# Will this change to a Trainium2 kernel pass its check?

The kernel runs 3 model parts in a row (sdxl, openelm, qwen317) on the 8 cores of one Trainium2 chip. It is written with Tile and Bass and kept as a source tree under src/, which a build step joins into one file. The check builds it, runs it in the instruction-level simulator with the race detector on, and compares the outputs with a reference. The source before the change passes.

## The change

~~~diff
--- a/src/common/consts.py
+++ b/src/common/consts.py
@@ -1,23 +1,27 @@
 from src.common.arena import F32, BF16
 from src.common.kernel import Alu
-VECTORS = {}
-ROWS = 0
-for _name, _n in (("sdxl_g_a", 10), ("sdxl_b_a", 10), ("sdxl_g_c", 10), ("sdxl_b_c", 10), ("sdxl_g_m", 10), ("sdxl_b_m", 10),
-                  ("sdxl_b_gate", 5), ("sdxl_b_up", 5), ("openelm_g_a", 12), ("openelm_g_m", 12), ("qwen317_g_m", 16)):
-    VECTORS[_name] = (ROWS, _n)
-    ROWS += _n
+GROUPS = ((("sdxl_g_a", 10), ("sdxl_b_a", 10)),
+          (("sdxl_g_c", 10), ("sdxl_b_c", 10), ("sdxl_g_m", 10), ("sdxl_b_m", 10), ("sdxl_b_gate", 5), ("sdxl_b_up", 5),
+           ("openelm_g_a", 12), ("openelm_g_m", 12), ("qwen317_g_m", 16)))
+VECTORS, ROWS = {}, [0, 0]
+for _g, _names in enumerate(GROUPS):
+    for _name, _n in _names:
+        VECTORS[_name] = (_g, ROWS[_g], _n)
+        ROWS[_g] += _n
 REGIONS = [
     ("ident", 130048, [128, 128], BF16, "setup", "end"),
     ("pair2", 130560, [128, 128], F32, "setup", "end"),
     ("pair4", 131072, [128, 128], F32, "setup", "end"),
-    ("vecs", 131584, [128, 128], F32, "s_self", "end"),
-    ("vstage", 132096, [128, 128], BF16, "setup", "s_self"),
+    ("vecs0", 131584, [128, 20], F32, "s_self", "s_self"),
+    ("vecs1", 131680, [128, 90], F32, "s_rows", "end"),
+    ("vstage0", 132096, [128, 128], BF16, "setup", "s_self"),
+    ("vstage1", 206720, [128, 128], BF16, "setup", "s_rows"),
     ("epsc", 211904, [128, 2], F32, "setup", "end"),
     ("identf", 211968, [128, 128], F32, "setup", "end"),
 ]
 def make(k):
     t, pool = k.t, k.pool
-    identf, pair2, pair4 = t["identf"], t["pair2"], t["pair4"]
+    identf = t["identf"]
     k.eps = {}
     for i, e in enumerate((1e-5, 1e-6)):
         k.eps[e] = t["epsc"][:, i:i + 1]
@@ -38,23 +42,25 @@
     pool.tensor_copy(t["permE"][:, :].rearrange("p (q m t) -> p q m t", q=4, m=2), identf[:, :].rearrange("p (m q t) -> p q m t", m=2, q=4))
     pool.memset(t["permQ"][:, :], 0.0)
     pool.tensor_copy(t["permQ"][:, :].rearrange("p (q m t) -> p q m t", q=4, m=2)[:, :, 0], identf[:, 0:64].rearrange("p (q t) -> p q t", q=4))
-def small_loads(k):
-    out = []
-    for name, (row, n) in VECTORS.items():
+def small_loads(k, group):
+    out, stage = [], k.t[f"vstage{group}"]
+    for name, (g, row, n) in VECTORS.items():
+        if g != group:
+            continue
         src = k.ins[name].rearrange("(k p) -> k p", p=128)
         if name.startswith("openelm"):
             src = k.ins[name].rearrange("(q j p) -> j q p", p=128, j=3)
-        out.append((k.t["vstage"], k.t["vstage"][row:row + n, :], src))
+        out.append((stage, stage[row:row + n, :], src))
     return out
-def turn_vectors(s):
-    t, n = s.k.t, ROWS
-    ps = s.k.pair[3][:, 1, :].bitcast(BF16)
-    m = s.pe.did(s.pe.eng.transpose(ps[:, 0:n], t["vstage"][0:n, :], t["ident"][0:n, 0:n]))
+def turn_vectors(s, group, bank):
+    t, n = s.k.t, ROWS[group]
+    ps = bank.bitcast(BF16)
+    m = s.pe.did(s.pe.eng.transpose(ps[:, 0:n], t[f"vstage{group}"][0:n, :], t["ident"][0:n, 0:n]))
     def copy():
         s.dve.wait(s.pe, m)
-        return s.dve.did(s.dve.eng.tensor_copy(t["vecs"][:, 0:n], ps[:, 0:n]))
+        return s.dve.did(s.dve.eng.tensor_copy(t[f"vecs{group}"][:, 0:n], ps[:, 0:n]))
     return copy
 def vec(k, name, i=0, n=1):
-    row, _ = VECTORS[name]
-    return k.t["vecs"][:, row + i:row + i + n]
+    group, row, _ = VECTORS[name]
+    return k.t[f"vecs{group}"][:, row + i:row + i + n]
 
--- a/src/common/setup.py
+++ b/src/common/setup.py
@@ -1,21 +1,23 @@
 import concourse.bass as bass
 from src.common import consts
-def small_loads(k):
+def own_rows(k):
     t, ins, pid = k.t, k.ins, k.pid
-    out = consts.small_loads(k)
-    own = lambda ap, pattern, **n: ap.rearrange(pattern, **n)[bass.ds(pid, 1)]
+    out = []
     for c in range(2):
         for h in range(2):
             p0 = 64 * c + 32 * h
             out.append((t["xr"], t["xr"][p0:p0 + 32, :], ins["sdxl_x"][bass.ds(pid * 32 + 256 * h, 32), 640 * c:640 * c + 640]))
-        for i, n in enumerate(("sdxl_b_o", "sdxl_b_co", "sdxl_b_down")):
+    for i, n in enumerate(("sdxl_b_o", "sdxl_b_co", "sdxl_b_down")):
+        for c in range(2):
             out.append((t["bias3"], t["bias3"][64 * c:64 * c + 64, i, :], ins[n][640 * c:640 * c + 640].unsqueeze(0).broadcast_to([64, 640])))
     return out
+def burst(k, name, eng, loads):
+    sem = k.tc.alloc_semaphore(name)
+    tensors = {id(t): t for t, _, _ in loads}
+    with k.tc.tile_critical(name=name, done={(sem, 16 * len(loads)): [t[:] for t in tensors.values()]}):
+        for _, part, source in loads:
+            eng.dma_start(out=part, in_=source).then_inc(sem, 16)
 def load(k, more):
-    loads = small_loads(k) + more
-    sem = k.tc.alloc_semaphore("small")
-    tensors = {id(t): t for t, _, _ in loads}
-    with k.tc.tile_critical(name="small", done={(sem, 16 * len(loads)): [t[:] for t in tensors.values()]}):
-        for _, part, source in loads:
-            k.act.dma_start(out=part, in_=source).then_inc(sem, 16)
+    burst(k, "small_act", k.act, consts.small_loads(k, 0))
+    burst(k, "small_pool", k.pool, own_rows(k) + consts.small_loads(k, 1) + more)
 
--- a/src/common/stream.py
+++ b/src/common/stream.py
@@ -5,11 +5,11 @@
     def __init__(self, k, loads):
         self.k, self.loads, self.i = k, loads, 0
         self.sems = [k.tc.alloc_semaphore(f"stream{i}") for i in range(RING)]
-    def go(self, *steps, hold=None):
+    def go(self, *steps, hold=()):
         k, done, counts = self.k, {}, [0] * RING
         with k.tc.tile_critical(name="stream_" + steps[0], done=done):
-            if hold is not None:
-                k.sp.keepalive_nop([k.sp.lower_ap(k.t[hold][:])])
+            for name in hold:
+                k.sp.keepalive_nop([k.sp.lower_ap(k.t[name][:])])
             for step in steps:
                 for tensor, part, source in self.loads[step]:
                     r = self.i % RING
@@ -19,6 +19,5 @@
                     counts[r] += 16
                     done.setdefault((self.sems[r], counts[r]), []).append(tensor[:])
                     self.i += 1
-            if hold is not None:
-                done[self.sems[r], counts[r]].append(k.t[hold][:])
+            done[self.sems[r], counts[r]].extend(k.t[name][:] for name in hold)
 
--- a/src/main.py
+++ b/src/main.py
@@ -5,7 +5,6 @@
 from src.openelm import attn as e_attn, ffn as e_ffn, hand_over, loads as e_loads, plan as e_plan, qkv as e_qkv, tables
 from src.qwen317 import ffn as q_ffn, intake as q_intake, loads as q_loads, plan as q_plan
 from src.sdxl import attn, cross_kv, ffn, intake, ln1, loads as s_loads, plan as s_plan, rows
-from src.common.exchange import all_gather
 STEPS = ["setup", "s_self", "s_ckv", "s_mix", "s_rows", "s_ag", "s_ffn", "s_rs", "e_in", "e_kv", "e_attn", "e_ag", "e_ffn", "e_rs",
          "q_in", "q_ag", "q_ffn", "q_rs", "q_sum", "end"]
 ALL8, FOUR = ("core_a", "core_b", "hbm"), ("core_a", "core_b")
@@ -26,29 +25,33 @@
     setup.load(k, tables.small_loads(k))
     consts.make(k)
     k.pool.memset(t["mixS"][:], 0.0)
+    intake.run(k)
+    consts.make_more(k)
+    tables.make(k)
     with section(k, "self") as s:
         attn.run(s, ln1.run(s))
     attn.exchange(k)
-    intake.run(k)
-    consts.make_more(k)
-    tables.make(k)
     cross_kv.run(k)
     cross_kv.exchange(k)
-    stream.go("wcq", "wco", "up", hold="mixR")
+    stream.go("wcq", "wco", "gate", hold=["mixR", "ckR", "cvR"])
     rows.run(k)
-    all_gather(k, [(t["h3R"][:], t["h3S"][:].rearrange("p k n -> p (k n)"))])
-    stream.go("down", "e_qkv", "e_wo", hold="h3R")
+    ffn.gather(k)
+    stream.go("up", "down", "e_qkv", "e_wo", hold=["h3R"])
     ffn.run(k)
     ffn.exchange(k)
     hand_over.run(k)
     e_qkv.exchange(k)
     hand_over.copy_out(k)
-    stream.go("e_up", "e_down", hold="kvR")
+    stream.go("e_up", "e_down", hold=["kvR", "y0R"])
     e_attn.run(k)
+    e_ffn.gather(k)
+    stream.go("q_up", "q_down", hold=["e_hR"])
     e_ffn.run(k)
-    stream.go("q_up", "q_down", hold="e_rsR")
+    e_ffn.exchange(k)
     q_intake.run(k)
+    q_ffn.gather(k)
     q_ffn.run(k)
+    q_ffn.exchange(k)
     q_intake.copy_out(k)
     q_ffn.finish(k)
 
--- a/src/openelm/attn.py
+++ b/src/openelm/attn.py
@@ -60,5 +60,5 @@
         s.ready(s.dve, d, t["e_hS"])
         s.finished(s.pe, *(t[x] for x in ("e_qT", "kvR", "ident", "identf", "pair4", "e_mask", "e_v", "e_P", "e_PT", "e_mT", "e_wo", "resid", "e_xn", "ste")), *k.pair)
         s.finished(s.act, *(t[x] for x in ("e_P", "e_PT", "e_mT", "e_xn", "ste", "epsc")), *k.pair)
-        s.finished(s.dve, *(t[x] for x in ("e_v", "e_P", "e_xn", "ste", "vecs", "resid")), *k.pair)
+        s.finished(s.dve, *(t[x] for x in ("e_v", "e_P", "e_xn", "ste", "vecs1", "resid")), *k.pair)
 
--- a/src/openelm/ffn.py
+++ b/src/openelm/ffn.py
@@ -41,7 +41,6 @@
         s.ready(dve, dve.n, src)
 def run(k):
     t = k.t
-    all_gather(k, [(t["e_hR"][:], t["e_hS"][:].rearrange("p k n -> p (k n)"))])
     with section(k, "openelm_ffn") as s:
         s.act.eng.preload_act_table(Act.Silu)
         banks = Banks(s)
@@ -49,6 +48,11 @@
         s.finished(s.pe, t["e_hR"], t["e_wg"], t["e_wu"], t["e_wdn"], t["e_hid"])
         s.finished(s.act, t["e_sil"], *k.pair)
         s.finished(s.dve, t["e_sil"], t["e_hid"], *k.pair)
+def gather(k):
+    t = k.t
+    all_gather(k, [(t["e_hR"][:], t["e_hS"][:].rearrange("p k n -> p (k n)"))])
+def exchange(k):
+    t = k.t
     scatter_sums(k, t["e_rsR"], [t["e_rsS0"], t["e_rsS1"]], 4)
 def finish(s):
     t, pe, dve = s.k.t, s.pe, s.dve
--- a/src/openelm/hand_over.py
+++ b/src/openelm/hand_over.py
@@ -15,7 +15,7 @@
         qkv.turn(s, qkv.rotate(s, n))
         s.finished(s.pe, *(t[x] for x in ("rsR", "identf", "ident", "permS", "pair4", "resid", "y0", "e_hT", "e_wqkv", "e_rot", "e_xn", "ste")), *k.pair)
         s.finished(s.act, *(t[x] for x in ("e_xn", "ste", "epsc", "e_q5")), *k.pair)
-        s.finished(s.dve, *(t[x] for x in ("e_xn", "ste", "vecs", "e_hT", "resid", "e_q5", "e_rot", "e_sq", "e_tmp", "e_tab", "e_qT")), *k.pair)
+        s.finished(s.dve, *(t[x] for x in ("e_xn", "ste", "vecs1", "e_hT", "resid", "e_q5", "e_rot", "e_sq", "e_tmp", "e_tab", "e_qT")), *k.pair)
         s.finished(s.pool, *(t[x] for x in ("e_q5", "e_tmp", "e_tab")))
 def copy_out(k):
     t = k.t
--- a/src/qwen317/ffn.py
+++ b/src/qwen317/ffn.py
@@ -51,15 +51,19 @@
         lane, out = (dve, act)[n % 2], t[f"q_rsS{n}"]
         lane.wait(pe, c)
         s.ready(lane, lane.did(lane.eng.tensor_copy(out[:], ps) if lane is dve else lane.eng.copy(out[:], ps)), out)
+def gather(k):
+    t = k.t
+    all_gather(k, [(t["q_hR"][:], t["q_hS"][:].rearrange("p a n -> p (a n)"))])
 def run(k):
     t = k.t
-    all_gather(k, [(t["q_hR"][:], t["q_hS"][:].rearrange("p a n -> p (a n)"))])
     with section(k, "qwen_ffn") as s:
         s.act.eng.preload_act_table(Act.Silu)
         down(s, up(s, gains(s)))
         s.finished(s.pe, t["q_hT"], t["q_wg"], t["q_wu"], t["q_hn"], t["q_hid"], t["q_wdn"], t["ident"])
-        s.finished(s.act, t["q_hR"], t["q_hT"], t["vecs"], t["q_sil"], *k.pair)
-        s.finished(s.dve, t["q_hR"], t["q_hT"], t["vecs"], t["q_sil"], t["q_hn"], t["q_hid"], *k.pair)
+        s.finished(s.act, t["q_hR"], t["q_hT"], t["vecs1"], t["q_sil"], *k.pair)
+        s.finished(s.dve, t["q_hR"], t["q_hT"], t["vecs1"], t["q_sil"], t["q_hn"], t["q_hid"], *k.pair)
+def exchange(k):
+    t = k.t
     rows = lambda n: t["q_rsR"][16 * n:16 * n + 16]
     send(k, [(rows(n), t[f"q_rsS{n}"][:], "rearrange", "R (S t) f -> S t R f", {}) for n in range(4)], [t["q_rsR"][:]])
 def finish(k):
--- a/src/sdxl/attn.py
+++ b/src/sdxl/attn.py
@@ -93,8 +93,8 @@
     heads.turn(9)
     heads.mix(4)
     s.finished(s.pe, *(t[n] for n in ("s_wq", "s_wk", "s_wv", "hT", "qT", "kT", "v", "PT", "ident")), k.pair[1], k.pair[2], k.pair[3])
-    s.finished(s.act, *(t[n] for n in ("qT", "v", "P", "PT", "mixS", "hT", "junk", "st1", "st2", "vecs", "epsc", "x1", "x3")), *k.pair)
-    s.finished(s.dve, *(t[n] for n in ("kT", "v", "P", "PT", "hT", "st1", "st2", "vecs", "x0", "x1", "x2", "x3", "xn0", "xn1", "xn2", "xn3")), *k.pair)
+    s.finished(s.act, *(t[n] for n in ("qT", "v", "P", "PT", "mixS", "hT", "junk", "st1", "st2", "vecs0", "epsc", "x1", "x3")), *k.pair)
+    s.finished(s.dve, *(t[n] for n in ("kT", "v", "P", "PT", "hT", "st1", "st2", "vecs0", "x0", "x1", "x2", "x3", "xn0", "xn1", "xn2", "xn3")), *k.pair)
 def exchange(k):
     t = k.t
     send(k, [(t["mixR"][:].rearrange("p s (r u) -> p s r u", r=8), t["mixS"][:], "rearrange", "R p S s u -> S p s R u", {})], [t["mixR"][:]])
--- a/src/sdxl/ffn.py
+++ b/src/sdxl/ffn.py
@@ -1,29 +1,35 @@
 from src.common.banks import Banks
 from src.common.consts import vec
-from src.common.exchange import scatter_sums
+from src.common.exchange import all_gather, scatter_sums
 from src.common.kernel import Act, Alu
 from src.common.order import section
 def up(s, banks):
     t, pe, act, dve = s.k.t, s.pe, s.act, s.dve
     h3 = t["h3R"][:].rearrange("p r (k m t) -> p k m r t", k=10, m=4)
-    done = []
-    for i in range(5):
-        counts, taken = [], [banks.take(), banks.take()]
-        for (_, ps), w in zip(taken, (t["s_wg"], t["s_wu"])):
-            for kk in range(10):
-                inst = pe.eng.matmul(ps, w[:, kk, 128 * i:128 * i + 128], h3[:, kk], start=kk == 0, stop=kk == 9)
-            counts.append(pe.did(inst))
-        (gq, gp), (uq, up_) = taken
-        gel = t["gel"][:, i % 2, :]
-        act.wait(pe, counts[0])
+    gates, ups, done = {}, {}, []
+    def product(out, w, i):
+        q, ps = banks.take()
+        for kk in range(10):
+            inst = pe.eng.matmul(ps, w[:, kk, 128 * i:128 * i + 128], h3[:, kk], start=kk == 0, stop=kk == 9)
+        out[i] = q, ps, pe.did(inst)
+    def hidden(i):
+        (gq, gp, g), (uq, up_, u), gel = gates[i], ups[i], t["gel"][:, i % 2, :]
+        act.wait(pe, g)
         if i > 1:
             act.wait(dve, done[i - 2])
         a = act.did(act.eng.activation(gel, gp, Act.Gelu_apprx_tanh, bias=vec(s.k, "sdxl_b_gate", i)))
         banks.read(gq, act, a)
-        dve.wait(pe, counts[1])
+        dve.wait(pe, u)
         dve.wait(act, a)
         done.append(dve.did(dve.eng.scalar_tensor_tensor(out=t["hid"][:, i, :], in0=up_, scalar=vec(s.k, "sdxl_b_up", i), in1=gel, op0=Alu.add, op1=Alu.mult)))
         banks.read(uq, dve, done[i])
+    for i in range(3):
+        product(gates, t["s_wg"], i)
+    for i in range(5):
+        product(ups, t["s_wu"], i)
+        hidden(i)
+        if i + 3 < 5:
+            product(gates, t["s_wg"], i + 3)
     return done
 def down(s, banks, hid):
     t, pe, act, dve = s.k.t, s.pe, s.act, s.dve
@@ -50,8 +56,11 @@
         hid = up(s, banks)
         down(s, banks, hid)
         s.finished(s.pe, t["h3R"], t["s_wg"], t["s_wu"], t["s_wdn"], t["hid"])
-        s.finished(s.act, t["gel"], t["vecs"], *k.pair)
-        s.finished(s.dve, t["gel"], t["hid"], t["vecs"], *k.pair)
+        s.finished(s.act, t["gel"], t["vecs1"], *k.pair)
+        s.finished(s.dve, t["gel"], t["hid"], t["vecs1"], *k.pair)
+def gather(k):
+    t = k.t
+    all_gather(k, [(t["h3R"][:], t["h3S"][:].rearrange("p k n -> p (k n)"))])
 def exchange(k):
     scatter_sums(k, k.t["rsR"], [k.t[f"rsS{m}"] for m in range(4)], 2)
 def finish(s):
--- a/src/sdxl/ln1.py
+++ b/src/sdxl/ln1.py
@@ -51,7 +51,7 @@
 def run(s):
     n, normed = {}, {}
     s.act.eng.preload_act_table_set("natural_log_exp_and_others")
-    copy = turn_vectors(s)
+    copy = turn_vectors(s, 0, s.k.pair[3][:, 1, :])
     n[0] = stats_dve(s, 0)
     n[1] = stats_act(s, 1)
     n[2] = stats_dve(s, 2)
@@ -63,6 +63,6 @@
     normed[2] = normalize(s, 2, n[2])
     normed[3] = normalize(s, 3, n[3])
     second = turn(s, 1, normed)
-    s.finished(s.pe, *(s.k.t[f"xn{j}"] for j in range(4)), s.k.t["ident"], s.k.t["vstage"])
+    s.finished(s.pe, *(s.k.t[f"xn{j}"] for j in range(4)), s.k.t["ident"], s.k.t["vstage0"])
     return first, second
 
--- a/src/sdxl/loads.py
+++ b/src/sdxl/loads.py
@@ -16,7 +16,9 @@
     for n in ("cq", "co"):
         w = tiles(ins["sdxl_w_" + n])
         out["w" + n] = [(t["s_w" + n], t["s_w" + n][:, 5 * i:5 * i + 5, :], w[:, 5 * i:5 * i + 5, :]) for i in range(2)]
-    out["up"] = [(t["s_wg"], t["s_wg"][:], tiles(ins["sdxl_w_gate"])), (t["s_wu"], t["s_wu"][:], tiles(ins["sdxl_w_up"]))]
+    for n in ("gate", "up"):
+        dst, w = t["s_w" + n[0]], tiles(ins["sdxl_w_" + n])
+        out[n] = [(dst, dst[:, 5 * i:5 * i + 5, :], w[:, 5 * i:5 * i + 5, :]) for i in range(2)]
     out["down"] = [(t["s_wdn"], t["s_wdn"][:], tiles(ins["sdxl_w_down"]))]
     return out
 
--- a/src/sdxl/plan.py
+++ b/src/sdxl/plan.py
@@ -35,7 +35,7 @@
     ("xr", 204800, [128, 640], BF16, "setup", "s_ckv"),
     ("mem", 111360, [128, 2048], BF16, "setup", "s_ckv"),
     ("memT", 115456, [128, 16, 128], BF16, "s_ckv", "s_ckv"),
-    ("ckvS", 206080, [128, 320], BF16, "s_ckv", "s_ckv"),
+    ("ckvS", 146432, [128, 320], BF16, "s_ckv", "s_ckv"),
     ("ckT", 147456, [128, 10, 128], BF16, "s_rows", "s_rows"),
     ("c_xn", 150016, [128, 640], BF16, "s_rows", "s_rows"),
     ("h2T", 151296, [128, 10, 64], BF16, "s_rows", "s_rows"),
--- a/src/sdxl/rows.py
+++ b/src/sdxl/rows.py
@@ -1,3 +1,4 @@
+from src.common.consts import turn_vectors
 from src.common.fold import halves, layer_norm, project, turn
 from src.common.kernel import Alu
 from src.common.order import section
@@ -11,8 +12,11 @@
         parts = lambda i: 64 if i % 3 == 2 else 128
         n = project(s, k.pair[0], lambda i: t["mixR"][0:parts(i), i % 3, 64 * (i // 3):64 * (i // 3) + 64],
                     lambda i: t["s_wo"][0:parts(i), i, :], range(12), resid=t["resid"])
+        copy = turn_vectors(s, 1, k.pair[3][:, 1, :])
         n = layer_norm(s, k.pair[0], n, t["c_xn"], t["stl"], k.pair[1][:, 0, :])
+        copied = copy()
         kept = keep(s, k.pair[0], 1)
+        s.dve.wait(s.dve, copied)
         n = turn(s, t["c_xn"], n, t["h2T"], k.pair[1][:, 1, :], "sdxl_g_c", "sdxl_b_c")
         keys = cross_kv.turn_keys(s, k.pair[3])
         q = cross.queries(s, n, keys)
@@ -24,7 +28,7 @@
         n = turn(s, t["f_xn"], n, t["h3S"], k.pair[1][:, 1, :], "sdxl_g_m", "sdxl_b_m")
         s.ready(s.dve, n, t["h3S"])
         s.finished(s.pe, *(t[x] for x in ("mixR", "s_wo", "resid", "identf", "ident", "pair2", "h2T", "s_wcq", "s_wco", "ckR", "cq", "cqT", "ckT",
-                                          "cvR", "cP", "cPT", "cmT", "c_xn", "f_xn", "stl")), *k.pair)
+                                          "cvR", "cP", "cPT", "cmT", "c_xn", "f_xn", "stl", "vstage1")), *k.pair)
         s.finished(s.act, *(t[x] for x in ("cq", "stl", "epsc", "stc", "cP", "cPT", "cmT")))
-        s.finished(s.dve, *(t[x] for x in ("resid", "bias3", "vecs", "h2T", "cq", "cqT", "ckT", "stc", "stl", "cP", "cPT", "cmT", "c_xn", "f_xn")), *k.pair)
+        s.finished(s.dve, *(t[x] for x in ("resid", "bias3", "vecs1", "h2T", "cq", "cqT", "ckT", "stc", "stl", "cP", "cPT", "cmT", "c_xn", "f_xn")), *k.pair)
 
~~~

## Review

The change splits vecs and vstage in two, moves small loads onto two queues, moves gathers and stream loads, and moves ckvS. Which bytes does src/sdxl/plan.py give to ckvS and its new neighbours?

~~~text
$ cat -n src/sdxl/plan.py | sed -n '1,54p'
1	from src.common.arena import F32, BF16
2	REGIONS = [
3	    ("s_wq", 0, [128, 10, 320], BF16, "setup", "s_self"),
4	    ("s_wk", 6400, [128, 10, 320], BF16, "setup", "s_self"),
5	    ("s_wv", 12800, [128, 10, 320], BF16, "setup", "s_self"),
6	    ("s_wckv", 19200, [128, 2, 16, 160], BF16, "setup", "s_ckv"),
7	    ("s_wo", 29440, [128, 12, 1280], BF16, "setup", "s_rows"),
8	    ("s_wcq", 60160, [128, 10, 1280], BF16, "setup", "s_rows"),
9	    ("s_wco", 85760, [128, 10, 1280], BF16, "setup", "s_rows"),
10	    ("s_wg", 0, [128, 10, 640], BF16, "s_mix", "s_ffn"),
11	    ("s_wu", 12800, [128, 10, 640], BF16, "s_mix", "s_ffn"),
12	    ("s_wdn", 111360, [128, 5, 1280], BF16, "s_ag", "s_ffn"),
13	    ("permS", 130304, [128, 128], BF16, "setup", "e_in"),
14	    ("stl", 132352, [128, 20], F32, "s_rows", "s_rows"),
15	    ("resid", 133376, [128, 640], F32, "setup", "end"),
16	    ("bias3", 135936, [128, 3, 640], BF16, "setup", "s_rows"),
17	    ("mixR", 139776, [128, 3, 256], BF16, "s_ckv", "s_rows"),
18	    ("ckR", 141312, [128, 8, 160], BF16, "s_ckv", "s_rows"),
19	    ("cvR", 143872, [128, 8, 160], BF16, "s_ckv", "s_rows"),
20	    ("h3R", 146432, [128, 8, 640], BF16, "s_ag", "s_ffn"),
21	    ("rsR", 156672, [128, 8, 640], BF16, "s_rs", "e_in"),
22	    ("y0R", 166912, [128, 8, 640], BF16, "e_kv", "q_in"),
23	    *((f"x{j}", 156672 + 2560 * j, [128, 1280], BF16, "setup", "s_self") for j in range(4)),
24	    *((f"xn{j}", 166912 + 2560 * j, [128, 1280], BF16, "s_self", "s_self") for j in range(4)),
25	    ("junk", 146432, [128, 1280], BF16, "s_self", "s_self"),
26	    ("st1", 132608, [128, 64], F32, "s_self", "s_self"),
27	    ("st2", 132864, [128, 30], F32, "s_self", "s_self"),
28	    ("hT", 177152, [128, 10, 512], BF16, "s_self", "s_self"),
29	    ("qT", 187392, [128, 3, 256], BF16, "s_self", "s_self"),
30	    ("kT", 188928, [128, 3, 512], BF16, "s_self", "s_self"),
31	    ("v", 192000, [128, 4, 320], BF16, "s_self", "s_self"),
32	    ("P", 194560, [128, 4, 512], BF16, "s_self", "s_self"),
33	    ("PT", 198656, [128, 2, 4, 256], BF16, "s_self", "s_self"),
34	    ("mixS", 202752, [128, 8, 3, 32], BF16, "setup", "s_ckv"),
35	    ("xr", 204800, [128, 640], BF16, "setup", "s_ckv"),
36	    ("mem", 111360, [128, 2048], BF16, "setup", "s_ckv"),
37	    ("memT", 115456, [128, 16, 128], BF16, "s_ckv", "s_ckv"),
38	    ("ckvS", 206080, [128, 320], BF16, "s_ckv", "s_ckv"),
39	    ("ckT", 147456, [128, 10, 128], BF16, "s_rows", "s_rows"),
40	    ("c_xn", 150016, [128, 640], BF16, "s_rows", "s_rows"),
41	    ("h2T", 151296, [128, 10, 64], BF16, "s_rows", "s_rows"),
42	    ("cq", 152576, [128, 640], BF16, "s_rows", "s_rows"),
43	    ("cqT", 153856, [128, 10, 64], BF16, "s_rows", "s_rows"),
44	    ("cmT", 155136, [128, 10, 64], BF16, "s_rows", "s_rows"),
45	    ("cP", 194560, [128, 10, 128], BF16, "s_rows", "s_rows"),
46	    ("cPT", 197120, [128, 10, 128], BF16, "s_rows", "s_rows"),
47	    ("stc", 132864, [128, 32], F32, "s_rows", "s_rows"),
48	    ("f_xn", 177152, [128, 640], BF16, "s_rows", "s_rows"),
49	    ("h3S", 178432, [128, 10, 64], BF16, "s_rows", "s_ag"),
50	    ("hid", 187392, [128, 5, 512], BF16, "s_ffn", "s_ffn"),
51	    ("gel", 192512, [128, 2, 512], BF16, "s_ffn", "s_ffn"),
52	    *((f"rsS{m}", 194560 + 2560 * m, [128, 1280], BF16, "s_ffn", "s_rs") for m in range(4)),
53	    ("y0", 204800, [128, 640], BF16, "e_in", "e_kv"),
54	]
~~~

src/sdxl/plan.py line 25 puts junk at 146432 until s_self and line 20 puts h3R there from s_ag, so the new ckvS, 640 bytes long, fits between in steps. How does src/common/arena.py turn regions into tiles and enforce overlaps?

~~~text
$ cat -n src/common/arena.py | sed -n '1,27p'
1	from concourse import mybir
2	F32, BF16 = mybir.dt.float32, mybir.dt.bfloat16
3	SLAB = 212480
4	SIZE = {F32: 4, BF16: 2}
5	class Arena:
6	    def __init__(self, nc, steps):
7	        self.nc, self.steps, self.regions, self.at = nc, steps, [], {}
8	        slab = nc.alloc_sbuf_tensor("arena", [128, SLAB // 4], F32)
9	        self.base = nc.lookup_mloc(slab).addr
10	        self.pair = [nc.alloc_psum_tensor(f"pair{i}", [128, 2, 512], F32) for i in range(4)]
11	    def place(self, name, offset, shape, dtype, first, last):
12	        size = SIZE[dtype]
13	        for n in shape[1:]:
14	            size *= n
15	        a, b = self.steps.index(first), self.steps.index(last)
16	        assert a <= b and name not in self.at, f"{name}: {first} comes after {last}, or a name used twice"
17	        assert offset % 32 == 0 and offset + size <= SLAB, f"{name}: [{offset}, {offset + size}) does not fit"
18	        for other, lo, hi, c, d in self.regions:
19	            clash = offset < hi and lo < offset + size and a <= d and c <= b
20	            assert not clash, f"{name} and {other} share bytes while both are live"
21	        self.regions.append((name, offset, offset + size, a, b))
22	        self.at[name] = self.nc.alloc_sbuf_tensor_at(name, list(shape), dtype, offset=self.base + offset)
23	    def place_all(self, table):
24	        for row in table:
25	            self.place(*row)
26	    def __getitem__(self, name):
27	        return self.at[name]
~~~

arena.py lines 18 to 20 assert that regions sharing bytes are disjoint in steps and line 22 allocates at a fixed address. What do section, ready, finished and wait in src/common/order.py guard?

~~~text
$ cat -n src/common/order.py | sed -n '1,36p'
1	from contextlib import contextmanager
2	class Lane:
3	    def __init__(self, name, eng, sem):
4	        self.name, self.eng, self.sem = name, eng, sem
5	        self.start()
6	    def start(self):
7	        self.n, self.seen = 0, {}
8	    def did(self, inst):
9	        inst.then_inc(self.sem, 1)
10	        self.n += 1
11	        return self.n
12	    def wait(self, lane, n=None):
13	        n = lane.n if n is None else n
14	        if self.seen.get(lane.name, 0) < n:
15	            self.eng.wait_ge(lane.sem, n)
16	            self.seen[lane.name] = n
17	class Section:
18	    def __init__(self, k, done):
19	        self.k, self.done, self.last = k, done, []
20	        self.pe, self.act, self.dve, self.pool = (k.lanes[n] for n in ("pe", "act", "dve", "pool"))
21	        for lane in k.lanes.values():
22	            lane.start()
23	    def ready(self, lane, n, *tensors):
24	        self.done.setdefault((lane.sem, n), []).extend(t[:] for t in tensors)
25	    def finished(self, lane, *tensors):
26	        self.last.append((lane, tensors))
27	    def close(self):
28	        for lane, tensors in self.last:
29	            self.ready(lane, lane.n, *tensors)
30	@contextmanager
31	def section(k, name):
32	    done = {}
33	    with k.tc.tile_critical(name=name, done=done):
34	        s = Section(k, done)
35	        yield s
36	        s.close()
~~~

order.py lines 23 to 29 record tensors per semaphore count, those given to finished at the lane's last count of the section, and lines 12 to 16 skip waits already seen. Hazards now: q_up loaded before e_ffn.run, pair[3] in rows. Which bytes and steps does src/qwen317/plan.py give the weights?

~~~text
$ cat -n src/qwen317/plan.py | sed -n '1,18p'
1	from src.common.arena import F32, BF16
2	REGIONS = [
3	    ("q_wg", 0, [128, 16, 768], BF16, "e_ag", "q_ffn"),
4	    ("q_wu", 24576, [128, 16, 768], BF16, "e_ag", "q_ffn"),
5	    ("q_wdn", 105472, [128, 6, 2048], BF16, "e_ag", "q_ffn"),
6	    ("permQ", 211136, [128, 128], BF16, "setup", "q_sum"),
7	    ("q_hR", 152576, [128, 8, 192], BF16, "q_ag", "q_ffn"),
8	    ("q_rsR", 156672, [64, 8, 512], BF16, "q_rs", "q_sum"),
9	    ("y2R", 166912, [128, 8, 512], BF16, "end", "end"),
10	    ("q_xn", 177152, [128, 512], BF16, "q_in", "q_in"),
11	    ("q_hS", 178176, [128, 12, 16], BF16, "q_in", "q_ag"),
12	    ("q_hT", 179200, [128, 16, 128], BF16, "q_ffn", "q_ffn"),
13	    ("q_sil", 183296, [128, 2, 384], BF16, "q_ffn", "q_ffn"),
14	    ("q_hn", 184832, [128, 768], BF16, "q_ffn", "q_ffn"),
15	    ("q_hid", 187392, [128, 6, 128], BF16, "q_ffn", "q_ffn"),
16	    *((f"q_rsS{n}", 194560 + 1024 * n, [128, 512], BF16, "q_ffn", "q_rs") for n in range(4)),
17	    ("y2", 201728, [128, 512], BF16, "q_sum", "end"),
18	]
~~~

Which tensors of src/openelm/plan.py lie on the bytes of the qwen317 weights, and until which step?

~~~text
$ cat -n src/openelm/plan.py | sed -n '1,37p'
1	from src.common.arena import F32, BF16
2	REGIONS = [
3	    ("e_wqkv", 25600, [128, 12, 1152], BF16, "s_ag", "e_in"),
4	    ("e_wo", 53248, [128, 6, 1536], BF16, "s_ag", "e_attn"),
5	    ("e_wg", 71680, [128, 12, 448], BF16, "e_kv", "e_ffn"),
6	    ("e_wu", 82432, [128, 12, 448], BF16, "e_kv", "e_ffn"),
7	    ("e_wdn", 93184, [112, 4, 1536], BF16, "e_kv", "e_ffn"),
8	    ("e_tab", 207360, [96, 4, 5, 32], F32, "s_ckv", "e_in"),
9	    ("e_mask", 209920, [128, 256], BF16, "s_ckv", "e_attn"),
10	    ("permE", 210432, [128, 128], BF16, "setup", "q_in"),
11	    ("e_cs", 210688, [96, 2, 32], BF16, "setup", "s_ckv"),
12	    ("e_g", 210816, [96, 2, 64], BF16, "setup", "s_ckv"),
13	    ("e_iq", 211072, [128, 1], F32, "setup", "s_ckv"),
14	    ("e_ik", 201728, [128, 256], F32, "s_ckv", "s_ckv"),
15	    ("kvR", 139776, [128, 3, 256], BF16, "e_kv", "e_attn"),
16	    ("e_hR", 146432, [128, 8, 384], BF16, "e_ag", "e_ffn"),
17	    ("e_rsR", 156672, [128, 8, 384], BF16, "e_rs", "q_in"),
18	    ("y1R", 166912, [128, 8, 384], BF16, "q_ag", "q_sum"),
19	    ("ste", 132352, [128, 32], F32, "e_in", "q_in"),
20	    ("e_xn", 177152, [128, 384], BF16, "e_in", "e_attn"),
21	    ("e_hT", 178176, [128, 12, 32], BF16, "e_in", "e_in"),
22	    ("e_q5", 179200, [96, 5, 64], F32, "e_in", "e_in"),
23	    ("e_tmp", 180480, [96, 4, 5, 32], F32, "e_in", "e_in"),
24	    ("e_rot", 183040, [96, 6, 64], BF16, "e_in", "e_in"),
25	    ("e_kvS", 183808, [128, 96], BF16, "e_in", "e_kv"),
26	    ("e_qT", 184064, [64, 3, 128], BF16, "e_in", "e_attn"),
27	    ("e_v", 184832, [128, 3, 2, 64], BF16, "e_attn", "e_attn"),
28	    ("e_P", 185600, [128, 3, 256], BF16, "e_attn", "e_attn"),
29	    ("e_sq", 187392, [96, 5, 64], F32, "e_in", "e_in"),
30	    ("e_PT", 187392, [128, 3, 2, 128], BF16, "e_attn", "e_attn"),
31	    ("e_mT", 188928, [128, 6, 32], BF16, "e_attn", "e_attn"),
32	    ("e_hS", 189440, [128, 12, 32], BF16, "e_attn", "e_ag"),
33	    ("e_hid", 190208, [112, 4, 256], BF16, "e_ffn", "e_ffn"),
34	    ("e_sil", 192512, [112, 2, 256], BF16, "e_ffn", "e_ffn"),
35	    *((f"e_rsS{m}", 194560 + 3072 * m, [128, 1536], BF16, "e_ffn", "e_rs") for m in range(2)),
36	    ("y1", 200704, [128, 384], BF16, "q_in", "q_ag"),
37	]
~~~

q_wu ends at 49152 and q_wdn starts at 105472, where e_wdn ends, so q_up beside e_ffn shares no bytes. Which PSUM banks does src/sdxl/rows.py use, around lines 8 to 29, where the second turn_vectors is inserted into pair[3]?

~~~text
$ cat -n src/sdxl/rows.py | sed -n '1,29p'
1	from src.common.fold import halves, layer_norm, project, turn
2	from src.common.kernel import Alu
3	from src.common.order import section
4	from src.sdxl import cross, cross_kv
5	def keep(s, pair, i):
6	    t, dve = s.k.t, s.dve
7	    return dve.did(dve.eng.tensor_tensor(out=halves(t["resid"][:]), in0=pair[:, :, 0:320], in1=halves(t["bias3"][:, i, :]), op=Alu.add))
8	def run(k):
9	    t = k.t
10	    with section(k, "rows") as s:
11	        parts = lambda i: 64 if i % 3 == 2 else 128
12	        n = project(s, k.pair[0], lambda i: t["mixR"][0:parts(i), i % 3, 64 * (i // 3):64 * (i // 3) + 64],
13	                    lambda i: t["s_wo"][0:parts(i), i, :], range(12), resid=t["resid"])
14	        n = layer_norm(s, k.pair[0], n, t["c_xn"], t["stl"], k.pair[1][:, 0, :])
15	        kept = keep(s, k.pair[0], 1)
16	        n = turn(s, t["c_xn"], n, t["h2T"], k.pair[1][:, 1, :], "sdxl_g_c", "sdxl_b_c")
17	        keys = cross_kv.turn_keys(s, k.pair[3])
18	        q = cross.queries(s, n, keys)
19	        cross.attend(s, q, keys)
20	        s.pe.wait(s.dve, kept)
21	        n = project(s, k.pair[0], lambda i: t["cmT"][:, i, :], lambda i: t["s_wco"][:, i, :], range(10), resid=t["resid"])
22	        n = layer_norm(s, k.pair[0], n, t["f_xn"], t["stl"], k.pair[1][:, 0, :])
23	        kept = keep(s, k.pair[0], 2)
24	        n = turn(s, t["f_xn"], n, t["h3S"], k.pair[1][:, 1, :], "sdxl_g_m", "sdxl_b_m")
25	        s.ready(s.dve, n, t["h3S"])
26	        s.finished(s.pe, *(t[x] for x in ("mixR", "s_wo", "resid", "identf", "ident", "pair2", "h2T", "s_wcq", "s_wco", "ckR", "cq", "cqT", "ckT",
27	                                          "cvR", "cP", "cPT", "cmT", "c_xn", "f_xn", "stl")), *k.pair)
28	        s.finished(s.act, *(t[x] for x in ("cq", "stl", "epsc", "stc", "cP", "cPT", "cmT")))
29	        s.finished(s.dve, *(t[x] for x in ("resid", "bias3", "vecs", "h2T", "cq", "cqT", "ckT", "stc", "stl", "cP", "cPT", "cmT", "c_xn", "f_xn")), *k.pair)
~~~

rows.py hands turn_keys pair[3], whose part 1 the change also gives to turn_vectors. Which waits does src/sdxl/cross_kv.py put before turn_keys writes pair[3]?

~~~text
$ cat -n src/sdxl/cross_kv.py | sed -n '1,41p'
1	from src.common.arena import BF16
2	from src.common.exchange import all_gather
3	from src.common.order import section
4	def run(k):
5	    t = k.t
6	    with section(k, "cross_kv") as s:
7	        pe, act, dve = s.pe, s.act, s.dve
8	        put = []
9	        for half in range(2):
10	            ps = k.pair[3][:, half, :].bitcast(BF16).rearrange("p (k n) -> p k n", k=8)
11	            for i in range(8):
12	                kk = 8 * half + i
13	                inst = pe.eng.transpose(ps[:, i, :], t["mem"][:, 128 * kk:128 * kk + 128], t["ident"][:, :])
14	            n = pe.did(inst)
15	            lane, out = (act, dve)[half], t["memT"][:, 8 * half:8 * half + 8, :]
16	            lane.wait(pe, n)
17	            put.append((lane, lane.did(lane.eng.tensor_copy(out, ps) if half else lane.eng.copy(out, ps))))
18	        ps = k.pair[2][:, 0, 0:320].rearrange("p (a n) -> p a n", a=2)
19	        for kk in range(16):
20	            pe.wait(*put[kk // 8])
21	            inst = pe.eng.matmul(ps, t["memT"][:, kk, :], t["s_wckv"][:, :, kk, :], start=kk == 0, stop=kk == 15)
22	        n = pe.did(inst)
23	        act.wait(pe, n)
24	        act.did(act.eng.copy(t["ckvS"][:, :], k.pair[2][:, 0, 0:320]))
25	        s.finished(pe, t["mem"], t["memT"], t["s_wckv"], t["ident"])
26	        s.finished(act, t["memT"], t["ckvS"], k.pair[3], k.pair[2])
27	        s.finished(dve, t["memT"], k.pair[3])
28	def exchange(k):
29	    t = k.t
30	    all_gather(k, [(t["ckR"][:], t["ckvS"][:, 0:160]), (t["cvR"][:], t["ckvS"][:, 160:320])])
31	def turn_keys(s, pair):
32	    t, pe, dve = s.k.t, s.pe, s.dve
33	    ck = t["ckR"][:].rearrange("p r f -> p (r f)")
34	    for part, n in ((0, 8), (1, 2)):
35	        ps = pair[:, part, :].bitcast(BF16).rearrange("p (k n) -> p k n", k=8)
36	        for i in range(n):
37	            b = 8 * part + i
38	            inst = pe.eng.transpose(ps[:, i, :], ck[:, 128 * b:128 * b + 128], t["ident"][:, :])
39	        dve.wait(pe, pe.did(inst))
40	        m = dve.did(dve.eng.tensor_copy(t["ckT"][:, 8 * part:8 * part + n, :], ps[:, 0:n, :]))
41	    return dve, m
~~~

cross_kv.py lines 34 to 40 transpose into pair[3] parts 0 and 1 with no PE wait of their own. Does PE wait in src/common/fold.py, in layer_norm or turn, for a DVE count at or past the vecs1 copy?

~~~text
$ cat -n src/common/fold.py | sed -n '1,51p'
1	from src.common.arena import BF16
2	from src.common.consts import vec
3	from src.common.kernel import Act, Alu
4	EPS_LN, EPS_RMS = 1e-5, 1e-6
5	def halves(ap):
6	    return ap.rearrange("p (a n) -> p a n", a=2)
7	def project(s, pair, lhs, w, steps, resid=None):
8	    pe, t = s.pe, s.k.t
9	    if resid is not None:
10	        for b in range(2):
11	            pe.eng.matmul(pair[:, b, 0:320], t["identf"][:, :], resid[:, 320 * b:320 * b + 320], start=True, stop=False)
12	    for i in steps:
13	        for b in range(2):
14	            for c in range(2):
15	                col = 640 * c + 320 * b
16	                inst = pe.eng.matmul(pair[64 * c:64 * c + 64, b, 0:320], lhs(i), w(i)[:, col:col + 320],
17	                                     start=resid is None and i == steps[0], stop=i == steps[-1])
18	    return pe.did(inst)
19	def layer_norm(s, pair, n, xn, st, small):
20	    k, pe, act, dve = s.k, s.pe, s.act, s.dve
21	    bn, mom, tot = st[:, 0:12].rearrange("p (a b) -> p a b", b=6), st[:, 12:14], st[:, 14:18]
22	    dve.wait(pe, n)
23	    for b in range(2):
24	        m = dve.did(dve.eng.bn_stats(out=bn[:, b, :], in_=pair[:, b, 0:320]))
25	    dve.wait(dve, m)
26	    dve.wait(dve, dve.did(dve.eng.bn_aggr(out=mom, in_=bn)))
27	    m = dve.did(dve.eng.scalar_tensor_tensor(out=mom[:, 1:2], in0=mom[:, 0:1], scalar=mom[:, 0:1], in1=mom[:, 1:2], op0=Alu.mult, op1=Alu.add))
28	    pe.wait(dve, m)
29	    m = pe.did(pe.eng.matmul(small[:, 0:2], k.t["pair2"][:, :], mom, start=True, stop=True))
30	    dve.wait(pe, m)
31	    dve.wait(dve, dve.did(dve.eng.tensor_copy(tot[:, 0:2], small[:, 0:2])))
32	    m = dve.did(dve.eng.scalar_tensor_tensor(out=tot[:, 2:3], in0=tot[:, 0:1], scalar=tot[:, 0:1], in1=tot[:, 1:2], op0=Alu.mult, op1=Alu.subtract))
33	    act.wait(dve, m)
34	    r = tot[:, 3:4]
35	    act.wait(act, act.did(act.eng.activation(r, tot[:, 2:3], Act.Ln, scale=-1.0, bias=k.eps[EPS_LN])))
36	    m = act.did(act.eng.activation(r, r, Act.Exp, scale=-0.5))
37	    dve.wait(act, m)
38	    return dve.did(dve.eng.tensor_scalar(out=halves(xn[:]), in0=pair[:, :, 0:320], scalar1=tot[:, 0:1], scalar2=r, op0=Alu.subtract, op1=Alu.mult))
39	def turn(s, xn, n, out, bank, gain, bias):
40	    k, pe, act, dve = s.k, s.pe, s.act, s.dve
41	    ps = bank.bitcast(BF16)[:, 0:640].rearrange("p (j n) -> p j n", j=5)
42	    pe.wait(dve, n)
43	    for j in range(5):
44	        inst = pe.eng.transpose(ps[:, j, :], xn[:, 128 * j:128 * j + 128], k.t["ident"][:, :])
45	    m = pe.did(inst)
46	    dve.wait(pe, m)
47	    for c in range(2):
48	        for j in range(5):
49	            m = dve.did(dve.eng.tensor_scalar(out=out[:, 5 * c + j, :], in0=ps[:, j, 64 * c:64 * c + 64], scalar1=vec(k, gain, 5 * c + j),
50	                                              scalar2=vec(k, bias, 5 * c + j), op0=Alu.mult, op1=Alu.add))
51	    return m
~~~

fold.py line 42 makes PE wait for the layer_norm count, one before the vecs1 copy, and no line between it and turn_keys makes PE wait for the copy, so pair[3] part 1 appears open. What do the docs say about how the race detector judges two unordered accesses and whether PSUM counts?

~~~text
$ grep -rnE '[Rr]ace detector|race_detect|vector clock|happens.before' docs
(library or docs, not printed)
~~~

For the ffn: which wait does take in src/common/banks.py put before a bank is reused, with three gate products ahead?

~~~text
$ cat -n src/common/banks.py | sed -n '1,12p'
1	class Banks:
2	    def __init__(self, s, order=range(8)):
3	        self.s, self.order, self.i, self.free = s, list(order), 0, {}
4	    def take(self):
5	        q = self.order[self.i % len(self.order)]
6	        self.i += 1
7	        if q in self.free:
8	            self.s.pe.wait(*self.free[q])
9	        return q, self.s.k.pair[q // 2][:, q % 2, :]
10	    def read(self, q, lane, n):
11	        self.free[q] = (lane, n)
12	        return lane, n
~~~

banks.py lines 7 and 8 make PE wait for a registered reader. In src/sdxl/cross.py, does queries or attend make PE wait on DVE before turn_keys's transposes, or only after?

~~~text
$ cat -n src/sdxl/cross.py | sed -n '1,60p'
1	from src.common.arena import BF16
2	from src.common.fold import halves, project
3	from src.common.kernel import Act, Alu, AX
4	GROUPS = ((0, 4), (4, 4), (8, 2))
5	def queries(s, n, free):
6	    k, t, pe, act, dve = s.k, s.k.t, s.pe, s.act, s.dve
7	    p = k.pair[2]
8	    pe.wait(dve, n)
9	    n = project(s, p, lambda i: t["h2T"][:, i, :], lambda i: t["s_wcq"][:, i, :], range(10))
10	    cq = halves(t["cq"][:])
11	    act.wait(pe, n)
12	    a = act.did(act.eng.activation(cq[:, 0, :], p[:, 0, 0:320], Act.Copy, scale=0.125))
13	    dve.wait(pe, n)
14	    d = dve.did(dve.eng.tensor_scalar(out=cq[:, 1, :], in0=p[:, 1, 0:320], scalar1=0.125, scalar2=None, op0=Alu.mult))
15	    ps = k.pair[3][:, 0, :].bitcast(BF16)[:, 0:640].rearrange("p (j n) -> p j n", j=5)
16	    pe.wait(*free)
17	    pe.wait(act, a)
18	    for j in range(5):
19	        if j == 2:
20	            pe.wait(dve, d)
21	        inst = pe.eng.transpose(ps[:, j, :], t["cq"][:, 128 * j:128 * j + 128], t["ident"][:, :])
22	    dve.wait(pe, pe.did(inst))
23	    return dve.did(dve.eng.tensor_copy(t["cqT"][:].rearrange("p (c j) n -> p j c n", c=2), ps.rearrange("p j (c n) -> p j c n", c=2)))
24	def attend(s, q, keys):
25	    k, t, pe, act, dve = s.k, s.k.t, s.pe, s.act, s.dve
26	    st = t["stc"]
27	    nmax, tot, inv = st[:, 0:10], st[:, 10:20], st[:, 20:30]
28	    banks = [k.pair[0][:, 0, :], k.pair[0][:, 1, :], k.pair[1][:, 0, :]]
29	    turned_in = [k.pair[2][:, 0, :], k.pair[2][:, 1, :], k.pair[1][:, 1, :]]
30	    cv = t["cvR"][:].rearrange("p r f -> p (r f)")
31	    exps, normed = {}, {}
32	    pe.wait(dve, q)
33	    pe.wait(*keys)
34	    scored = []
35	    for (b0, n), bank in zip(GROUPS, banks):
36	        ps = bank.rearrange("p (b n) -> p b n", b=4)
37	        for b in range(n):
38	            for p in range(2):
39	                rows = slice(64 * p, 64 * p + 64)
40	                inst = pe.eng.matmul(ps[rows, b, :], t["cqT"][rows, b0 + b, :], t["ckT"][rows, b0 + b, :], start=True, stop=True)
41	        scored.append((ps, pe.did(inst)))
42	    for g, (b0, n) in enumerate(GROUPS):
43	        ps, m = scored[g]
44	        dve.wait(pe, m)
45	        m = dve.did(dve.eng.tensor_reduce(out=nmax[:, b0:b0 + n], in_=ps[:, 0:n, :], axis=AX.X, op=Alu.max, negate=True))
46	        act.wait(dve, m)
47	        for b in range(b0, b0 + n):
48	            exps[g] = act.did(act.eng.activation(t["cP"][:, b, :], ps[:, b - b0, :], Act.Exp, bias=nmax[:, b:b + 1], accum_out=tot[:, b:b + 1]))
49	    for g, (b0, n) in enumerate(GROUPS):
50	        dve.wait(act, exps[g])
51	        dve.wait(dve, dve.did(dve.eng.reciprocal(inv[:, b0:b0 + n], tot[:, b0:b0 + n])))
52	        for b in range(b0, b0 + n):
53	            normed = dve.did(dve.eng.tensor_scalar(out=t["cP"][:, b, :], in0=t["cP"][:, b, :], scalar1=inv[:, b:b + 1], scalar2=None, op0=Alu.mult))
54	        pt = turned_in[g].bitcast(BF16).rearrange("p (b n) -> p b n", b=8)
55	        pe.wait(dve, normed)
56	        for b in range(n):
57	            inst = pe.eng.transpose(pt[:, b, :], t["cP"][:, b0 + b, :], t["ident"][:, :])
58	        m = pe.did(inst)
59	        lane, out = (act, dve, act)[g], t["cPT"][:, b0:b0 + n, :]
60	        lane.wait(pe, m)
~~~

cross.py line 16 waits for turn_keys only after its transposes, so nothing read guards pair[3] part 1. The docs search pointed to memories/02-psum.md, lines 189 and 206. Does its rule judge by order or by time?

~~~text
$ cat -n docs/trainium-docs/memories/02-psum.md | sed -n '180,222p'
(library or docs, not printed)
~~~

02-psum.md line 206 says that unordered accesses of two engines to one bank and quadrant raise a conflict. The decisive lines are fold.py 42 and cross_kv.py 34 to 38. Does the changed kernel's check report PE and DVE unordered on pair[3] part 1?

## Verdict

1. The change makes rows.run transpose vstage1 into pair[3] part 1 and copy it to vecs1 on DVE after layer_norm. Before, rows.run used pair[3] from turn_keys onward, and turn_vectors ran in the self section.
2. DVE is guarded: ahead of the copy DVE waits in layer_norm for a PE count past the vstage1 transpose (fold.py line 30), and dve.wait(dve, copied) precedes the readers of vecs1 in turn.
3. PE is not. layer_norm returns DVE count N (fold.py line 38), so the copy is N+1. turn makes PE wait for N (line 42), and its later waits are DVE's. turn_keys (cross_kv.py 34 to 38) then transposes into parts 0 and 1 without a PE wait. The first later PE wait, cross.py line 8, comes after those transposes. PE's write of part 1 is thus unordered with DVE's read of the same columns 0 to 89. 02-psum.md line 206 makes this a conflict.
4. Closed: ckvS 146432 to 147072 lies between junk (s_self) and h3R (s_ag) in steps; q_wu ends at 49152 and q_wdn starts at 105472, clear of e_wg, e_wu and e_wdn; Banks.take waits for registered readers (banks.py 7 and 8).
5. Result: data race.

Forecast: data race.

## The check

~~~text
tile_stack_sdxl_openelm_qwen317.py: 33 modules, 1365 lines
E   concourse.bass_interp.WorkerRaceCondition: Worker process crashed during simulation: 1 (exit code 1), 2 (exit code 1), 3 (exit code 1), 4 (exit code 1), 5 (exit code 1), 7 (exit code 1), 8 (exit code 1)
E   Worker 1 raised bass_rust.PsumBankConflict: PSUM bank conflict (core 0): PE WRITE(pair3) and the earlier DVE READ(pair3) both use PSUM bank 7, partitions 0-31, and nothing orders them: the earlier instruction is DVE instruction #73 and engine PE is only synchronized with DVE instructions through #72. Two engines may not access one 2048-byte PSUM bank within the same 32-partition quadrant at the same time, reads included and whether or not their bytes overlap (here partitions 0-127 on DVE and 0-127 on PE): the bank is one single-ported RAM per partition and the hardware does not arbitrate. On trn2 the NEFF runs to completion and NRT reports TRAINIUM_NC_ERROR_TYPE_PSUM_COLLISION (NRT_EXEC_COMPLETED_WITH_ERR, code 1004), a colliding read can return corrupted data and a colliding Activation or DVE write is mostly dropped; measured for every pairing of a PE write, an Activation read or write and a DVE read or write in one block, clean across quadrants and across banks. Order the two with a semaphore wait, or put them on different banks. (neuron-cc's scheduler fences such pairs, in a p
E   Prior Instruction I-935 : DVE TensorCopy wait:S[lane_act]>=45 out=[dt.float32@timed_kernel/vecs1_105_set:[[90, 128], [1, 90]]] in=[dt.bfloat16@pair3_set+1024:[[2048, 128], [1, 90]]]  update:S[lane_dve]++1 layer=timed_kernel
E   Current Instruction I-965 :  PE Matmult out=[dt.bfloat16@pair3_set+1024:[[2048, 128], [1, 128]]] in=[dt.bfloat16@timed_kernel/ident_101_set:[[128, 128], [1, 128]], dt.bfloat16@timed_kernel/ckR_125_set+1024:[[1280, 128], [1, 128]]] start_tensor_calc=True stop_tensor_calc=True is_transpose=True tile_size=(128, 128) tile_position=(0, 0)  layer=timed_kernel
E   Prior READ AP: PhysicalAccessPattern(ap=[[2048, 128], [1, 90]], offset=1024, dtype=dt.bfloat16, dynamic_ap_info=None, memref='pair3', memsetref='pair3_set', shape_register=None, bass_ap=None)
E   Current WRITE AP: PhysicalAccessPattern(ap=[[2048, 128], [1, 128]], offset=1024, dtype=dt.bfloat16, dynamic_ap_info=None, memref='pair3', memsetref='pair3_set', shape_register=None, bass_ap=None)
E   Prior Instruction Traceback:
E     File "test_sim_stack_sdxl_openelm_qwen317.py", line 1161, in test_tile_stack_sdxl_openelm_qwen317
E       _rtest()
E     File "test_sim_stack_sdxl_openelm_qwen317.py", line 867, in test_tile_stack_sdxl_openelm_qwen317
E       _ret = tile_stack_sdxl_openelm_qwen317_kernel(tc, ins, outs)
E     File "src/main.py:37, in tile_stack_sdxl_openelm_qwen317_kernel
E       sdxl_rows__run(k)
E     File "src/sdxl/rows.py:17, in sdxl_rows__run
E       copied = copy()
E     File "src/common/consts.py:61, in copy
E       return s.dve.did(s.dve.eng.tensor_copy(t[f"vecs{group}"][:, 0:n], ps[:, 0:n]))
E   Current Instruction Traceback:
E     File "test_sim_stack_sdxl_openelm_qwen317.py", line 1161, in test_tile_stack_sdxl_openelm_qwen317
E       _rtest()
E     File "test_sim_stack_sdxl_openelm_qwen317.py", line 867, in test_tile_stack_sdxl_openelm_qwen317
E       _ret = tile_stack_sdxl_openelm_qwen317_kernel(tc, ins, outs)
E     File "src/main.py:37, in tile_stack_sdxl_openelm_qwen317_kernel
E       sdxl_rows__run(k)
E     File "src/sdxl/rows.py:21, in sdxl_rows__run
E       keys = sdxl_cross_kv__turn_keys(s, k.pair[3])
E     File "src/sdxl/cross_kv.py:38, in sdxl_cross_kv__turn_keys
E       inst = pe.eng.transpose(ps[:, i, :], ck[:, 128 * b:128 * b + 128], t["ident"][:, :])
E   (The other workers' errors are in this exception's `raised`, and on stderr.)
1 failed
~~~

## Finding the cause

The check reports PsumBankConflict on PSUM bank 7: the DVE copy to vecs1, instruction 73, against the PE transpose at cross_kv.py line 38, with PE synchronized through 72. Which lines of the changed src/sdxl/rows.py lie between the copy and turn_keys, where a PE wait could stand?

~~~text
$ cat -n src/sdxl/rows.py | sed -n '9,34p'
9	def run(k):
10	    t = k.t
11	    with section(k, "rows") as s:
12	        parts = lambda i: 64 if i % 3 == 2 else 128
13	        n = project(s, k.pair[0], lambda i: t["mixR"][0:parts(i), i % 3, 64 * (i // 3):64 * (i // 3) + 64],
14	                    lambda i: t["s_wo"][0:parts(i), i, :], range(12), resid=t["resid"])
15	        copy = turn_vectors(s, 1, k.pair[3][:, 1, :])
16	        n = layer_norm(s, k.pair[0], n, t["c_xn"], t["stl"], k.pair[1][:, 0, :])
17	        copied = copy()
18	        kept = keep(s, k.pair[0], 1)
19	        s.dve.wait(s.dve, copied)
20	        n = turn(s, t["c_xn"], n, t["h2T"], k.pair[1][:, 1, :], "sdxl_g_c", "sdxl_b_c")
21	        keys = cross_kv.turn_keys(s, k.pair[3])
22	        q = cross.queries(s, n, keys)
23	        cross.attend(s, q, keys)
24	        s.pe.wait(s.dve, kept)
25	        n = project(s, k.pair[0], lambda i: t["cmT"][:, i, :], lambda i: t["s_wco"][:, i, :], range(10), resid=t["resid"])
26	        n = layer_norm(s, k.pair[0], n, t["f_xn"], t["stl"], k.pair[1][:, 0, :])
27	        kept = keep(s, k.pair[0], 2)
28	        n = turn(s, t["f_xn"], n, t["h3S"], k.pair[1][:, 1, :], "sdxl_g_m", "sdxl_b_m")
29	        s.ready(s.dve, n, t["h3S"])
30	        s.finished(s.pe, *(t[x] for x in ("mixR", "s_wo", "resid", "identf", "ident", "pair2", "h2T", "s_wcq", "s_wco", "ckR", "cq", "cqT", "ckT",
31	                                          "cvR", "cP", "cPT", "cmT", "c_xn", "f_xn", "stl", "vstage1")), *k.pair)
32	        s.finished(s.act, *(t[x] for x in ("cq", "stl", "epsc", "stc", "cP", "cPT", "cmT")))
33	        s.finished(s.dve, *(t[x] for x in ("resid", "bias3", "vecs1", "h2T", "cq", "cqT", "ckT", "stc", "stl", "cP", "cPT", "cmT", "c_xn", "f_xn")), *k.pair)
~~~

rows.py lines 17 to 21 show the copy, keep, one DVE wait on the copy and turn before turn_keys, with no PE wait on the copy among them. Does a PE wait for copied just ahead of turn_keys order the two accesses of bank 7 and let the check run to the end?

PsumBankConflict names the DVE TensorCopy from pair3 to vecs1, DVE instruction 73, and the PE transpose of ckR into pair3 from an offset of 1024 bf16 elements, which is pair[3] part 1; PE is synchronized through DVE instruction 72. Line 15 of rows.py, added by the change, hands pair[3][:, 1, :] to turn_vectors, and line 17 puts the copy directly behind layer_norm on DVE. In turn, fold.py line 42 makes PE wait for layer_norm's count, one before the copy. Line 19 orders DVE with its own copy and holds nothing on PE. turn_keys at line 21 then transposes into part 1 (cross_kv.py line 38) with no PE wait for the copy.

~~~diff
--- a/src/sdxl/rows.py
+++ b/src/sdxl/rows.py
@@ -18,6 +18,7 @@
         kept = keep(s, k.pair[0], 1)
         s.dve.wait(s.dve, copied)
         n = turn(s, t["c_xn"], n, t["h2T"], k.pair[1][:, 1, :], "sdxl_g_c", "sdxl_b_c")
+        s.pe.wait(s.dve, copied)
         keys = cross_kv.turn_keys(s, k.pair[3])
         q = cross.queries(s, n, keys)
         cross.attend(s, q, keys)
~~~

PE now waits for the DVE count of the vecs1 copy before turn_keys writes pair[3], so the conflict on bank 7 should vanish. The DVE copy waits for an earlier PE count, so no cycle arises. The check likely passes; a later hidden fault in the exchanges or holds is the remaining doubt.

~~~text
tile_stack_sdxl_openelm_qwen317.py: 33 modules, 1366 lines
Relative error of output 0 in the simulator: 5.079e-03
Relative error of output 1 in the simulator: 6.381e-03
Relative error of output 2 in the simulator: 7.505e-03
1 passed
~~~

## Why

In src/sdxl/rows.py the change has PE transpose vstage1 into pair[3] part 1 and DVE copy it to vecs1 right after layer_norm. PE's wait in turn (src/common/fold.py, line 42) covers layer_norm's DVE count, one before the copy, and the added s.dve.wait(s.dve, copied) holds DVE alone. PE then reaches turn_keys, whose transposes at src/sdxl/cross_kv.py line 38 write that part too. The check raised PsumBankConflict on bank 7: the copy was DVE instruction 73, and PE was synchronized through 72. With s.pe.wait(s.dve, copied) added before turn_keys as the sole edit, the check passed.

To carry away: in the rows section, turn_keys's PE writes to pair[3] part 1 failed with the vecs1 copy ahead and no PE wait covering it, and held without that copy, as before the change, or with PE waiting for its count first.

Read before the verdict: src/sdxl/plan.py:1-54, src/common/arena.py:1-27, src/common/order.py:1-36, src/qwen317/plan.py:1-18, src/openelm/plan.py:1-37, src/sdxl/rows.py:1-29, src/sdxl/cross_kv.py:1-41, src/common/fold.py:1-51, src/common/banks.py:1-12, src/sdxl/cross.py:1-60, docs/trainium-docs/memories/02-psum.md:180-222.
